# Will this change to a Trainium2 kernel pass its check?

The kernel runs 3 model parts in a row (ditxl, bertb, codegen350) on the 8 cores of one Trainium2 chip. It is written with Tile and Bass and kept as a source tree under src/, which a build step joins into one file. The check builds it, runs it in the instruction-level simulator with the race detector on, and compares the outputs with a reference. The source before the change passes.

## The change

~~~diff
--- a/src/bertb/layer.py
+++ b/src/bertb/layer.py
@@ -8,6 +8,7 @@
 DVE = "S0 S1 S2 T0 S3 T1 S4 T2 S5 T3 X0 T4 T5 X1"
 def run(c):
     loads.vectors(c)
+    codegen.early(c)
     qkv.values_sp(c)
     loads.late(c)
     codegen.run(c)
--- a/src/bertb/mlp.py
+++ b/src/bertb/mlp.py
@@ -1,9 +1,10 @@
 from concourse import mybir
 from src.common import exchange, norms
+from src.common.arena import BF
 from src.common.blocks import by_tiles, transposes
 from src.common.stream import landed
 from src.bertb import proj
-from src.bertb.config import EPS, HM, KT, MY_T
+from src.bertb.config import D, EPS, HM, KT, MY_T, T
 from src.bertb.loads import AT
 ALU, AF = mybir.AluOpType, mybir.ActivationFunctionType
 WIDE = 8 * MY_T
@@ -61,5 +62,7 @@
     g.wait_ge(s.bd_dve, 5)
     exchange.gather(c, a["bxT3_all"][:], a["bxT3"][:], s.rx_x3)
     g.wait_ge(s.rx_x3, exchange.PER_SEND)
-    exchange.gather(c, a["by_all"][:], a["by"][:], s.rx_y1)
+    exchange.gather_rows(c, y_all(c)[:, :], a["by"][:], s.rx_y1)
+def y_all(c):
+    return c.a.dram("by_dram", (T, D), BF)
 
--- a/src/bertb/plan.py
+++ b/src/bertb/plan.py
@@ -5,7 +5,7 @@
     "r1": [[("bw_up", (128, KT, HM * 128), BF)]],
     "r2": [[("bw_qkv", (128, 3, KT, D), BF)]],
     "r3": [[("bw_o", (128, KT, D), BF)]],
-    "r4": [[("by_all", (MY_T, 8, D), BF), ("bxT3_all", (128, 8, KT * MY_T), BF)]],
+    "r4": [[("bxT3_all", (128, 8, KT * MY_T), BF)]],
     "r6": [[("bw_down", (128, HM, D), BF)]],
     "kt": [[
         ("bkT_all", (128, 8, KT * MY_T), BF), ("bv_all", (128, 3, HEADS, E + 1), BF),
--- a/src/bertb/qkv.py
+++ b/src/bertb/qkv.py
@@ -55,7 +55,7 @@
     exchange.gather(c, a["bkT_all"][:], a["bkT"][:], s.rx_k)
     g.wait_ge(s.bq_dve, 4)
     g.wait_ge(s.b_pool, 1)
-    exchange.send(c, v_all(c)[:, :], a["bv"][:].rearrange("p h e -> p (h e)"), s.rx_v, repeat="R p f -> S (R p) f")
+    exchange.gather_rows(c, v_all(c)[:, :], a["bv"][:].rearrange("p h e -> p (h e)"), s.rx_v)
     g.wait_ge(s.rx_k, exchange.PER_SEND)
     g.wait_ge(s.bv_in, 16)
 def residual(c):
@@ -63,6 +63,6 @@
     g.wait_ge(*landed(c, AT["bbo"]))
     g.tensor_tensor(a["bx1"][:], a["dy"][0:MY_T, 0:D], a["bbo"][:], ALU.add).then_inc(s.b_pool, 1)
 def values_sp(c):
-    c.sp.wait_ge(c.s.rx_v, exchange.PER_SEND)
+    c.sp.wait_ge(c.s.rx_v, exchange.PER_SHARED)
     c.sp.dma_start(out=c.a["bv_all"][:], in_=v_all(c)[:, :].rearrange("(s p) (h e) -> p s h e", p=128, h=HEADS)).then_inc(c.s.bv_in, 16)
 
--- a/src/codegen350/layer.py
+++ b/src/codegen350/layer.py
@@ -1,14 +1,15 @@
-from src.codegen350 import attn, mlp, prep, qkv
+from src.codegen350 import attn, loads, mlp, qkv
 SENDS = 20
 def run(c):
+    loads.rows(c)
     qkv.pool(c)
+    mlp.rows_pool(c)
     mlp.pool(c)
     c.pool.wait_ge(c.s.tx, SENDS * c.pool.remote_dma_broadcast_local_sem_inc)
     qkv.pe(c)
     mlp.up_pe(c)
     attn.scores_pe(c)
     attn.values_pe(c)
-    mlp.rows_pe(c)
     mlp.down_pe(c)
     mlp.sum_pe(c)
     qkv.act(c)
--- a/src/codegen350/loads.py
+++ b/src/codegen350/loads.py
@@ -1,29 +1,34 @@
-from src.common.exchange import PER_SEND
+from src.bertb.mlp import y_all
+from src.common.exchange import PER_SEND, PER_SHARED
 from src.common.stream import issue
 from src.bertb.loads import LOADS as BEFORE
 from src.codegen350.config import B, HALF
-NAMES = ["k0", "k1", "cos", "sin", "wq", "wk", "wv", "up", "down", "o0", "o1", "bd", "v0", "v1"]
+NAMES = ["up", "down", "cos", "sin", "wq", "wk", "wv", "k0", "k1", "bd", "o0", "o1", "v0", "v1"]
 AT = {n: BEFORE + i for i, n in enumerate(NAMES)}
 LOADS = BEFORE + len(NAMES)
 def cache(c, name, out, past):
     for j in (0, 1):
         src = past[HALF * j : HALF * j + HALF].rearrange("b h (p s) e -> p (b h) (s e)", s=2)
         issue(c, AT[f"{name}{j}"], out[64 * j : 64 * j + 64].rearrange("p i h f -> p (i h) f"), src)
+def early(c):
+    issue(c, AT["up"], c.a["cw_up"][:], c.x["codegen350_w_up"][:, :].rearrange("(k p) c -> p k c", p=128))
 def run(c):
     a, x, s = c.a, c.x, c.s
-    c.sp.wait_ge(s.bs_pe, 1)
-    cache(c, "k", a["ck"], x["codegen350_k_past"])
+    issue(c, AT["down"], a["cw_down"][:], x["codegen350_w_down"][:, :].rearrange("(k p) c -> p k c", p=128))
     c.sp.wait_ge(s.bp_pe, 3)
     for n in ("cos", "sin"):
         issue(c, AT[n], a[f"c{n}"][:], x[f"codegen350_{n}"][0, :].partition_broadcast(128))
     for i, n in enumerate("qkv"):
         issue(c, AT[f"w{n}"], a["cw"][:, i, :, :], x[f"codegen350_w_{n}"][:, :].rearrange("(k p) c -> p k c", p=128))
-    issue(c, AT["up"], a["cw_up"][:], x["codegen350_w_up"][:, :].rearrange("(k p) c -> p k c", p=128))
-    issue(c, AT["down"], a["cw_down"][:], x["codegen350_w_down"][:, :].rearrange("(k p) c -> p k c", p=128))
-    for i in (0, 1):
-        issue(c, AT[f"o{i}"], a["cw_o"][64 * i : 64 * i + 64, :, :], x["codegen350_w_o"][:, :].rearrange("(h e) c -> e h c", h=2))
+    c.sp.wait_ge(s.bs_pe, 1)
+    cache(c, "k", a["ck"], x["codegen350_k_past"])
     issue(c, AT["bd"], a["cbd"][:], x["codegen350_b_down"][:].partition_broadcast(B))
     c.sp.wait_ge(s.bd_pe, 1)
     c.sp.wait_ge(s.rx_x3, PER_SEND)
+    for i in (0, 1):
+        issue(c, AT[f"o{i}"], a["cw_o"][64 * i : 64 * i + 64, :, :], x["codegen350_w_o"][:, :].rearrange("(h e) c -> e h c", h=2))
     cache(c, "v", a["cv"], x["codegen350_v_past"])
+def rows(c):
+    c.sp.wait_ge(c.s.rx_y1, PER_SHARED)
+    c.sp.dma_start(out=c.a["crows"][:], in_=y_all(c)[288:384, :]).then_inc(c.s.cx_in, 16)
 
--- a/src/codegen350/mlp.py
+++ b/src/codegen350/mlp.py
@@ -20,16 +20,12 @@
         bias = c.a["cols"][:, COL_UP + m : COL_UP + m + 1]
         last = c.act.activation(c.a["chidT"][:, m, :], c.a.bank(7)[:, B * m : B * m + B], AF.Gelu_apprx_tanh, bias=bias)
     last.then_inc(c.s.cu_act, 1)
-def rows_pe(c):
-    y, a = c.a["by_all"], c.a
-    c.pe.wait_ge(c.s.rx_y1, exchange.PER_SEND)
-    c.pe.wait_ge(c.s.cs_act, 1)
-    c.pe.wait_ge(c.s.cs_dve, 3)
-    for lo, hi, src in ((0, 512, 0), (512, 768, 512), (768, 1024, 0)):
-        ps = a.bank(4 + lo // 512)[0:B, lo % 512 : lo % 512 + hi - lo]
-        c.pe.matmul(ps, a["id_b"][0:48, 0:96], y[:, 6, src : src + hi - lo], start=True, stop=False)
-        last = c.pe.matmul(ps, a["shift"][0:48, :], y[:, 7, src : src + hi - lo], start=False, stop=True)
-    last.then_inc(c.s.cd_pe, 1)
+def rows_pool(c):
+    c.pool.wait_ge(c.s.cx_in, 16)
+    c.pool.wait_ge(*landed(c, AT["bd"]))
+    for lo, hi, src in ((0, 768, 0), (768, 1024, 0)):
+        last = c.pool.tensor_tensor(c.a["cx"][:, lo:hi], c.a["crows"][:, src : src + hi - lo], c.a["cbd"][:, lo:hi], ALU.add)
+    last.then_inc(c.s.cx_pool, 1)
 def down_pe(c):
     a = c.a
     for n in ("down", "o0", "o1"):
@@ -52,26 +48,22 @@
 def parts(c, n):
     return c.a["cpart"][:, 4 * n : 4 * n + 4, :].rearrange("p s f -> p (s f)"), c.a.bank(PARTS[n])[0:B, :]
 def act(c):
-    c.act.wait_ge(c.s.cd_pe, 3)
+    c.act.wait_ge(c.s.cd_pe, 2)
     c.act.copy(*parts(c, 1)).then_inc(c.s.cd_act, 1)
 def dve(c):
     a, v, s = c.a, c.dve, c.s
     v.wait_ge(s.cd_pe, 1)
-    v.wait_ge(*landed(c, AT["bd"]))
-    for n in (0, 1):
-        last = v.tensor_tensor(a["cx"][:, at(n)], a.bank(4 + n)[0:B, :], a["cbd"][:, at(n)], ALU.add)
-    last.then_inc(s.cd_dve, 1)
-    v.wait_ge(s.cd_pe, 2)
     v.tensor_copy(*parts(c, 0)).then_inc(s.cd_dve, 1)
-    v.wait_ge(s.cd_pe, 4)
+    v.wait_ge(s.cd_pe, 3)
     v.tensor_copy(a["cslice"][:], a.bank(6)[0:B, 0:128]).then_inc(s.cd_dve, 1)
+    v.wait_ge(s.cx_pool, 1)
     v.wait_ge(s.rx_sum, exchange.PER_SEND)
     v.tensor_tensor(a["cy"][:], a["call"][:].rearrange("p r f -> p (r f)"), a["cx"][:], ALU.add).then_inc(s.cd_dve, 1)
 def pool(c):
     a, s, g = c.a, c.s, c.pool
-    g.wait_ge(s.cd_dve, 2)
+    g.wait_ge(s.cd_dve, 1)
     g.wait_ge(s.cd_act, 1)
     exchange.all_to_all(c, a["crecv"][:], a["cpart"][:], s.rx_part)
-    g.wait_ge(s.cd_dve, 3)
+    g.wait_ge(s.cd_dve, 2)
     exchange.gather(c, a["call"][:], a["cslice"][:], s.rx_sum)
 
--- a/src/codegen350/plan.py
+++ b/src/codegen350/plan.py
@@ -4,9 +4,9 @@
     "r1": [[("ckT", (128, GROUPS, 128), BF), ("crot", (128, 4, 32, 16), F32), ("cwq2", (128, 2, KT, 128), BF)]],
     "r2": [[("ck", (128, HALF, 2, 128), BF)]],
     "r3": [[("cw", (128, 3, KT, 128), BF), ("ccos", (128, 16), BF), ("csin", (128, 16), BF)]],
-    "r5": [[("dy_all_stays", (128, 9216), BF), ("cbd", (B, D), BF)]],
+    "r4": [[("bxT3_stays", (128, 2304), BF), ("crows", (B, 768), BF), ("cbd", (B, D), BF)]],
+    "r5": [[("cw_up", (128, KT, 512), BF), ("cw_down", (128, HM, D), BF), ("cw_o", (128, 2, D), BF)]],
     "r6": [[("cv", (128, HALF, 2, 128), BF)]],
-    "kt": [[("cw_up", (128, KT, 512), BF), ("cw_down", (128, HM, D), BF), ("cw_o", (128, 2, D), BF)]],
     "act": [[
         ("chT", (128, KT, B), BF), 
         ("cqb", (128, 2, 2, HALF, 2), BF), ("cprod", (128, 2, 2, HALF), F32), ("cs", (128, 2, GROUPS), F32),
--- a/src/common/arena.py
+++ b/src/common/arena.py
@@ -35,7 +35,7 @@
         return self.made[name]
     def dram(self, name, shape, dtype):
         if name not in self.made:
-            self.made[name] = self.nc.dram_tensor(name, list(shape), dtype)
+            self.made[name] = self.nc.dram_tensor(name, list(shape), dtype, addr_space="Shared")
         self.used[name] = self.made[name]
         return self.made[name]
     def bank(self, i, n=1):
--- a/src/common/exchange.py
+++ b/src/common/exchange.py
@@ -1,17 +1,11 @@
 PER_SEND = 16
+PER_SHARED = 32
 def send(c, out, src, rx, **how):
     return c.pool.remote_dma_broadcast_einops(out, src, rx, c.s.tx, **how)
 def gather(c, out, src, rx):
     return send(c, out, src, rx, repeat="R p f -> S p R f")
 def all_to_all(c, out, src, rx):
     return send(c, out, src, rx, rearrange="R p S f -> S p R f")
-WORLD = [list(range(8))]
-def tile_broadcast(tc, out, src, **how):
-    with tc.collective(replica_groups=WORLD, shared_outs=[out], sems=1) as cc:
-        inc = cc.remote_dma_broadcast_einops(out, src, remote_sem=cc.sems[0], **how)
-        cc.wait_inc(cc.sems[0], inc, acquire=[out])
-def tile_gather(tc, out, src):
-    tile_broadcast(tc, out, src, repeat="R p f -> S p R f")
-def tile_all_to_all(tc, out, src):
-    tile_broadcast(tc, out, src, rearrange="R p S f -> S p R f")
+def gather_rows(c, out, src, rx):
+    return send(c, out, src, rx, repeat="R p f -> S (R p) f")
 
--- a/src/common/order.py
+++ b/src/common/order.py
@@ -16,7 +16,7 @@
         for n in ("pe", "act", "dve", "pool"):
             done[getattr(c.s, f"end_{name}_{n}"), 1] = used
         for n, key in late.items():
-            done[key] = [c.a[n][:]]
+            done[key] = [c.a.made[n][:]]
 class Sems:
     def __init__(self, tc):
         self.__dict__["tc"] = tc
--- a/src/ditxl/mlp.py
+++ b/src/ditxl/mlp.py
@@ -1,8 +1,9 @@
 from concourse import mybir
 from src.common import exchange
+from src.common.arena import BF
 from src.common.blocks import warm
 from src.common.stream import landed
-from src.ditxl.config import CHUNK, COL_UP, HT, KT, MY_T
+from src.ditxl.config import CHUNK, COL_UP, D, HT, KT, MY_T, T
 from src.ditxl.loads import AT
 ALU, AF = mybir.AluOpType, mybir.ActivationFunctionType
 DOWN = (4, 5, 6, 7, 0, 1)
@@ -96,7 +97,9 @@
         c.dve.drain()
         c.dve.tensor_tensor(c.a["dy"][:, at(n)], c.a["dtmp"][:], c.a["dx1"][:, at(n)], ALU.add).then_inc(c.s.f_dve, 1)
         c.dve.drain()
+def y_all(c):
+    return c.a.dram("dy_dram", (T, D), BF)
 def y_send(c):
     c.pool.wait_ge(c.s.f_dve, 3)
-    exchange.gather(c, c.a["dy_all"][:], c.a["dy"][:], c.s.rx_y)
+    exchange.gather_rows(c, y_all(c)[:, :], c.a["dy"][:], c.s.rx_y)
 
--- a/src/ditxl/plan.py
+++ b/src/ditxl/plan.py
@@ -5,7 +5,7 @@
     "r2": [[("dx", (128, 6, D), BF), ("dhT", (128, KT, T), BF)]],
     "r3": [[("dw_qkv", (128, KT, 3, MY_E), BF)]],
     "r4": [[("dw_o", (128, KT, D), BF)], [("drecv", (MY_T, 8, D), BF)]],
-    "r5": [[("dw_up", (128, KT, HID), BF), ("dw_down", (128, 5, D), BF)], [("dy_all", (MY_T, 8, D), BF)]],
+    "r5": [[("dw_up", (128, KT, HID), BF), ("dw_down", (128, 5, D), BF)]],
     "r6": [
         [("dqk", (72, 2, 2, T), BF), ("dv", (128, 6, 2, E + 1), BF), ("dpT", (128, 2, 6, T), BF), ("dp", (128, 4, T), BF)],
         [("dh2_all", (128, 8, KT * MY_T), BF), ("dhidT", (128, 5, T), BF), ("dsend", (128, 6, D), BF)],
--- a/src/schedule.py
+++ b/src/schedule.py
@@ -4,7 +4,7 @@
 from src.codegen350.plan import PLAN as CODEGEN350
 from src.common import consts
 from src.common.arena import Arena
-from src.common.exchange import PER_SEND
+from src.common.exchange import PER_SHARED
 from src.common.order import Ctx, section
 from src.ditxl import layer as ditxl
 from src.ditxl.plan import PLAN as DITXL
@@ -14,13 +14,14 @@
     c = Ctx(tc, a, ins)
     with section(c, "ditxl"):
         ditxl.run(c)
-    with section(c, "bertb", late=[(c.s.rx_y, PER_SEND, "dy_all"), (c.s.rx_y1, PER_SEND, "by_all")]):
+    late = [(c.s.rx_y, PER_SHARED, "dy_dram"), (c.s.rx_y1, PER_SHARED, "by_dram")]
+    with section(c, "bertb", late=late):
         bertb.run(c)
-    y = outs[0]
-    nc.sync.dma_start(out=y[384:768, :].rearrange("(r i) d -> i r d", i=48), in_=a["dy_all"][0:48, :, :])
-    nc.sync.dma_start(out=y[0:384, :].rearrange("(r i) d -> i r d", i=48), in_=a["dy_all"][48:96, :, :])
+    y, by_owner = outs[0], a.made["dy_dram"][:, :].rearrange("(r h i) d -> h r i d", r=8, h=2)
+    for half, lo in ((0, 384), (1, 0)):
+        nc.sync.dma_start(out=y[lo : lo + 384, :].rearrange("(r i) d -> r i d", i=48), in_=by_owner[half])
     with section(c, "codegen350"):
         codegen350.run(c)
-    nc.sync.dma_start(out=outs[1][:, :].rearrange("(r i) d -> i r d", i=48), in_=a["by_all"][:])
+    nc.sync.dma_start(out=outs[1][:, :], in_=a.made["by_dram"][:, :])
     nc.sync.dma_start(out=outs[2][:, :], in_=a["cy"][:])
 
~~~

## Review

The diff's hunk in src/common/order.py replaces c.a[n][:] by c.a.made[n][:] in the late part of section, and src/schedule.py now passes dy_dram and by_dram as late names. Starting from that hunk: what does section wait for at its end, which accesses does it attach to which semaphore, and how are semaphores handed out?

~~~text
$ cat -n src/common/order.py | sed -n '1,60p'
1	from contextlib import contextmanager
2	def steps(c, order, table):
3	    for step in order.split():
4	        f = table[step[0]]
5	        f(c, int(step[1:])) if step[1:] else f(c)
6	@contextmanager
7	def section(c, name, late=()):
8	    done = {}
9	    c.a.used.clear()
10	    with c.tc.tile_critical(name=name, done=done):
11	        yield
12	        for n, engine in (("pe", c.pe), ("act", c.act), ("dve", c.dve), ("pool", c.pool)):
13	            engine.drain().then_inc(getattr(c.s, f"end_{name}_{n}"), 1)
14	        late = {n: (sem, count) for sem, count, n in late}
15	        used = [t[:] for n, t in c.a.used.items() if n not in late] + [c.a.psum[:]]
16	        for n in ("pe", "act", "dve", "pool"):
17	            done[getattr(c.s, f"end_{name}_{n}"), 1] = used
18	        for n, key in late.items():
19	            done[key] = [c.a[n][:]]
20	class Sems:
21	    def __init__(self, tc):
22	        self.__dict__["tc"] = tc
23	    def __getattr__(self, name):
24	        self.__dict__[name] = self.tc.alloc_semaphore(f"k_{name}", fresh=name.startswith("rx"))
25	        return self.__dict__[name]
26	class Ctx:
27	    def __init__(self, tc, arena, ins):
28	        self.tc, self.nc, self.a, self.x = tc, tc.nc, arena, ins
29	        self.pe, self.act, self.dve, self.pool, self.sp = tc.nc.tensor, tc.nc.scalar, tc.nc.vector, tc.nc.gpsimd, tc.nc.sync
30	        self.s = Sems(tc)
31	        self.ring = [getattr(self.s, f"load{i}") for i in range(24)]
~~~

The diff's hunk in src/common/arena.py turns dram tensors into Shared ones; the unchanged line after it records them in used. From that hunk: how does the arena place the regions r4, r5 and kt, and what does used contain?

~~~text
$ cat -n src/common/arena.py | sed -n '1,60p'
1	from concourse import mybir
2	BF, F32 = mybir.dt.bfloat16, mybir.dt.float32
3	SIZE = {BF: 2, F32: 4}
4	BANK = 512
5	FIRST = 16512
6	SIZES = {"const": 8192, "r1": 36864, "r2": 27648, "r3": 9216, "r4": 20736, "r5": 21888, "r6": 36864, "act": 30720, "kt": 20480}
7	REGIONS, _at = {}, FIRST
8	for _name, _bytes in SIZES.items():
9	    REGIONS[_name] = (_at, _bytes)
10	    _at += _bytes
11	class Arena:
12	    def __init__(self, nc, plans):
13	        self.nc, self.where, self.made, self.used = nc, {}, {}, {}
14	        for plan in plans:
15	            for region, tenants in plan.items():
16	                base, size = REGIONS[region]
17	                for tenant in tenants:
18	                    at = 0
19	                    for name, shape, dtype in tenant:
20	                        assert name not in self.where, name
21	                        self.where[name] = (base + at, shape, dtype)
22	                        n = SIZE[dtype]
23	                        for d in shape[1:]:
24	                            n *= d
25	                        at += -(-n // 32) * 32
26	                    assert at <= size, (region, [t[0] for t in tenant], at, size)
27	        slab = nc.alloc_sbuf_tensor("arena", [128, sum(SIZES.values()) // 2], BF)
28	        assert nc.sbuf_base <= FIRST + sum(SIZES.values()) + 32, (nc.sbuf_base, slab)
29	        self.psum = nc.alloc_psum_tensor("psum", [128, 8 * BANK], F32)
30	    def __getitem__(self, name):
31	        if name not in self.made:
32	            offset, shape, dtype = self.where[name]
33	            self.made[name] = self.nc.alloc_sbuf_tensor_at(name, list(shape), dtype, offset=offset)
34	        self.used[name] = self.made[name]
35	        return self.made[name]
36	    def dram(self, name, shape, dtype):
37	        if name not in self.made:
38	            self.made[name] = self.nc.dram_tensor(name, list(shape), dtype)
39	        self.used[name] = self.made[name]
40	        return self.made[name]
41	    def bank(self, i, n=1):
42	        return self.psum[:, i * BANK : (i + n) * BANK]
43	    def bank16(self, i, n=1):
44	        return self.bank(i, n).bitcast(BF)
~~~

Lines 13 to 19 of src/common/order.py attach used tiles, late ones excepted, to the end semaphores; lines 8 to 26 of src/common/arena.py overlay tenants per region without tracking lifetimes. The diff reorders NAMES and the issues in src/codegen350/loads.py through issue and landed of src/common/stream.py. How do those assign ring semaphores, and does issue order have to match AT?

~~~text
$ cat -n src/common/stream.py | sed -n '1,40p'
1	def landed(c, i):
2	    return c.ring[i % len(c.ring)], 16 * (i // len(c.ring) + 1)
3	def issue(c, i, out, src):
4	    r = len(c.ring)
5	    if i >= r:
6	        c.sp.wait_ge(c.ring[i % r], 16 * (i // r))
7	    c.sp.dma_start(out=out, in_=src).then_inc(c.ring[i % r], 16)
~~~

src/common/arena.py lines 6 to 10 give r4 20736 bytes and r5 21888 bytes, and nothing there guards reuse of bytes inside a section. The diff adds reads of crows and cbd on the pool engine in src/codegen350/mlp.py. From its hunks: which waits and counts of cd_pe, cs_act, cs_dve stand in down_pe, sum_pe and the neighbours that lost rows_pe?

~~~text
$ cat -n src/codegen350/mlp.py | sed -n '1,78p'
1	from concourse import mybir
2	from src.common import exchange
3	from src.common.blocks import by_tiles
4	from src.common.stream import landed
5	from src.codegen350.config import B, COL_UP, D, HM, KT
6	from src.codegen350.loads import AT
7	AF, ALU = mybir.ActivationFunctionType, mybir.AluOpType
8	WIDE = 512
9	PARTS = (2, 3)
10	def at(n):
11	    return slice(WIDE * n, WIDE * n + WIDE)
12	def up_pe(c):
13	    c.pe.wait_ge(*landed(c, AT["up"]))
14	    c.pe.wait_ge(c.s.cj_dve, 1)
15	    outs = [c.a.bank(7)[:, B * m : B * m + B] for m in range(HM)]
16	    by_tiles(c.nc, outs, lambda m, k: c.a["cw_up"][:, k, 128 * m : 128 * m + 128], lambda m, k: c.a["chT"][:, k, :], KT).then_inc(c.s.cu_pe, 1)
17	def up_act(c):
18	    c.act.wait_ge(c.s.cu_pe, 1)
19	    for m in range(HM):
20	        bias = c.a["cols"][:, COL_UP + m : COL_UP + m + 1]
21	        last = c.act.activation(c.a["chidT"][:, m, :], c.a.bank(7)[:, B * m : B * m + B], AF.Gelu_apprx_tanh, bias=bias)
22	    last.then_inc(c.s.cu_act, 1)
23	def rows_pe(c):
24	    y, a = c.a["by_all"], c.a
25	    c.pe.wait_ge(c.s.rx_y1, exchange.PER_SEND)
26	    c.pe.wait_ge(c.s.cs_act, 1)
27	    c.pe.wait_ge(c.s.cs_dve, 3)
28	    for lo, hi, src in ((0, 512, 0), (512, 768, 512), (768, 1024, 0)):
29	        ps = a.bank(4 + lo // 512)[0:B, lo % 512 : lo % 512 + hi - lo]
30	        c.pe.matmul(ps, a["id_b"][0:48, 0:96], y[:, 6, src : src + hi - lo], start=True, stop=False)
31	        last = c.pe.matmul(ps, a["shift"][0:48, :], y[:, 7, src : src + hi - lo], start=False, stop=True)
32	    last.then_inc(c.s.cd_pe, 1)
33	def down_pe(c):
34	    a = c.a
35	    for n in ("down", "o0", "o1"):
36	        c.pe.wait_ge(*landed(c, AT[n]))
37	    c.pe.wait_ge(c.s.cu_act, 1)
38	    for n in (0, 1):
39	        for m in range(HM):
40	            c.pe.matmul(a.bank(PARTS[n])[0:B, :], a["chidT"][:, m, :], a["cw_down"][:, m, at(n)], start=m == 0, stop=False)
41	    c.pe.wait_ge(c.s.cv_dve, 3)
42	    for n in (0, 1):
43	        for h in (0, 1):
44	            last = c.pe.matmul(a.bank(PARTS[n])[0:B, :], a["cmixT"][:, h, :], a["cw_o"][:, h, at(n)], start=False, stop=h == 1)
45	        last.then_inc(c.s.cd_pe, 1)
46	def sum_pe(c):
47	    c.pe.wait_ge(c.s.rx_part, exchange.PER_SEND)
48	    ps = c.a.bank(6)[0:B, 0:128]
49	    for r in range(8):
50	        last = c.pe.matmul(ps, c.a["id_b"][0:B, 0:B], c.a["crecv"][:, r, :], start=r == 0, stop=r == 7)
51	    last.then_inc(c.s.cd_pe, 1)
52	def parts(c, n):
53	    return c.a["cpart"][:, 4 * n : 4 * n + 4, :].rearrange("p s f -> p (s f)"), c.a.bank(PARTS[n])[0:B, :]
54	def act(c):
55	    c.act.wait_ge(c.s.cd_pe, 3)
56	    c.act.copy(*parts(c, 1)).then_inc(c.s.cd_act, 1)
57	def dve(c):
58	    a, v, s = c.a, c.dve, c.s
59	    v.wait_ge(s.cd_pe, 1)
60	    v.wait_ge(*landed(c, AT["bd"]))
61	    for n in (0, 1):
62	        last = v.tensor_tensor(a["cx"][:, at(n)], a.bank(4 + n)[0:B, :], a["cbd"][:, at(n)], ALU.add)
63	    last.then_inc(s.cd_dve, 1)
64	    v.wait_ge(s.cd_pe, 2)
65	    v.tensor_copy(*parts(c, 0)).then_inc(s.cd_dve, 1)
66	    v.wait_ge(s.cd_pe, 4)
67	    v.tensor_copy(a["cslice"][:], a.bank(6)[0:B, 0:128]).then_inc(s.cd_dve, 1)
68	    v.wait_ge(s.rx_sum, exchange.PER_SEND)
69	    v.tensor_tensor(a["cy"][:], a["call"][:].rearrange("p r f -> p (r f)"), a["cx"][:], ALU.add).then_inc(s.cd_dve, 1)
70	def pool(c):
71	    a, s, g = c.a, c.s, c.pool
72	    g.wait_ge(s.cd_dve, 2)
73	    g.wait_ge(s.cd_act, 1)
74	    exchange.all_to_all(c, a["crecv"][:], a["cpart"][:], s.rx_part)
75	    g.wait_ge(s.cd_dve, 3)
76	    exchange.gather(c, a["call"][:], a["cslice"][:], s.rx_sum)
~~~

Lines 3 to 7 of src/common/stream.py put load i on ring slot i modulo 24, after load i-24; src/codegen350/mlp.py lines 26 and 27 made PE await cs_act and cs_dve before banks 2 and 3 (lines 9, 40). The diff sets PER_SHARED to 32 for Shared DRAM. Where does the library decide a broadcast's destinations and increments for such tensors?

~~~text
$ grep -rnE 'def remote_dma_broadcast|remote_dma_broadcast_local_sem_inc|[Ss]hared_outs|addr_space.*Shared|is_shared' lib/concourse
(library or docs, not printed)
~~~

The listing did not yet show destinations or increments for Shared tensors; lib/concourse/bass.py line 811 is where it defines remote_dma_broadcast_einops, which src/common/exchange.py of the diff calls with repeat. For a Shared DRAM output: which cores write, and which semaphores are raised and by how much?

~~~text
$ cat -n lib/concourse/bass.py | sed -n '784,862p'
(library or docs, not printed)
~~~

Those lines wrap the two access patterns and pass the call to the parent class, so destinations and increments were not shown; still open are the count of 32, banks 2 and 3, the bytes of r4 and r5, and load order. What do the docs say of increments when a broadcast writes a Shared destination, the tensor type set in src/common/arena.py by the diff?

~~~text
$ grep -rnE '(Shared|shared).*(\b32\b|\b16\b|increment|remote_sem|semaphore|both cores|twice|one of the pair|each core)|(\b32\b|increment|remote_sem|both cores|twice).*(Shared|shared (DRAM|HBM|out))' docs
(library or docs, not printed)
~~~

Those docs lines did not show how many increments a Shared destination brings, so the count of 32 stays open. Next is the dropped guard: src/codegen350/mlp.py lines 26 and 27 ordered banks 2 to 5 behind cs_act and cs_dve, and the diff's layer.py hunk calls attn.scores_pe and attn.values_pe ahead of down_pe. Which banks do these use, who reads them, and what do they await?

~~~text
$ cat -n src/codegen350/attn.py | sed -n '1,80p'
1	from concourse import mybir
2	from src.common.blocks import transposes
3	from src.common.stream import landed
4	from src.codegen350.config import B, GROUPS, HALF
5	from src.codegen350.loads import AT
6	from src.codegen350.prep import FILLS, ON_DVE
7	ALU, AF, X = mybir.AluOpType, mybir.ActivationFunctionType, mybir.AxisListType
8	def turned(c):
9	    return c.a.bank(4)[0:GROUPS, 0:256].rearrange("p (s j b) -> p s j b", s=2, j=2)
10	def new(c):
11	    return c.a.bank(5)[0:GROUPS, 256:258]
12	def scores_pe(c):
13	    a, pe = c.a, c.pe
14	    pe.wait_ge(c.s.ck_act, FILLS - len(ON_DVE))
15	    pe.wait_ge(c.s.ck_dve, len(ON_DVE))
16	    pe.wait_ge(c.s.cj_dve, 2)
17	    ps = a.bank(3)[:, 0 : 4 * GROUPS].rearrange("p (g c) -> p g c", c=4)
18	    for g in range(GROUPS):
19	        last = pe.matmul(ps[:, g, :], a["ckT"][:, g, :], a["cqb"][:, g // HALF, :, g % HALF, :], start=True, stop=True)
20	    last.then_inc(c.s.cs_pe, 1)
21	    pe.wait_ge(c.s.cj_dve, 3)
22	    for j in (0, 1):
23	        last = pe.matmul(new(c)[:, j : j + 1], a["cprod"][:, j].rearrange("p h i -> p (h i)"), a["ones_f"][:], start=True, stop=True)
24	    last.then_inc(c.s.cs_pe, 1)
25	    pe.wait_ge(c.s.cs_dve, 1)
26	    transposes(c.nc, a.bank(4)[0:GROUPS, 0:256], [a["cs"][:, s, :] for s in (0, 1)], a["id_f"]).then_inc(c.s.cs_pe, 1)
27	def softmax_dve(c):
28	    a, v, s = c.a, c.dve, c.s
29	    v.wait_ge(s.cs_pe, 1)
30	    ps, out = a.bank(3)[:, 0 : 4 * GROUPS].rearrange("p (g c) -> p g c", c=4), a["cs"][:].rearrange("p s g -> p g s")
31	    for j in (0, 1):
32	        at = slice(64 * j, 64 * j + 64)
33	        last = v.tensor_copy(out[at], ps[at, :, 2 * j : 2 * j + 2])
34	    last.then_inc(s.cs_dve, 1)
35	    nmax, rinv = a["cnmax"], a["crinv"]
36	    v.wait_ge(s.cs_pe, 3)
37	    v.reduce_max(nmax[:], turned(c).rearrange("p s j b -> p j s b"), X.XY, negate=True)
38	    v.drain()
39	    v.scalar_tensor_tensor(nmax[:], new(c), -1.0, nmax[:], op0=ALU.mult, op1=ALU.min).then_inc(s.cs_dve, 1)
40	    v.drain()
41	    v.tensor_tensor(a["cnew"][:], new(c), nmax[:], ALU.add).then_inc(s.cs_dve, 1)
42	    v.wait_ge(s.cs_act, 2)
43	    v.tensor_tensor(a["csum"][:], a["csum"][:], a["cnew"][:], ALU.add)
44	    v.drain()
45	    v.reciprocal(rinv[:], a["csum"][:])
46	    v.drain()
47	    for j in (0, 1):
48	        last = v.tensor_scalar(a["cp"][:, :, j, :], a["cp"][:, :, j, :], rinv[:, j : j + 1], None, op0=ALU.mult)
49	    last.then_inc(s.cs_dve, 1)
50	    v.tensor_tensor(a["cnew"][:], a["cnew"][:], rinv[:], ALU.mult)
51	    v.drain()
52	    for j in (0, 1):
53	        last = v.tensor_scalar(a["cnew_rows"][:, j, :], a["mask48"][:], a["cnew"][:, j : j + 1], None, op0=ALU.mult)
54	    last.then_inc(s.cs_dve, 1)
55	def softmax_act(c):
56	    a, s = c.a, c.s
57	    c.act.wait_ge(s.cs_dve, 2)
58	    for j in (0, 1):
59	        last = c.act.activation(a["cp"][:, :, j, :], turned(c)[:, :, j, :], AF.Exp, bias=a["cnmax"][:, j : j + 1], accum_out=a["csum"][:, j : j + 1])
60	    last.then_inc(s.cs_act, 1)
61	    c.act.wait_ge(s.cs_dve, 3)
62	    c.act.activation(a["cnew"][:], a["cnew"][:], AF.Exp).then_inc(s.cs_act, 1)
63	def back(c):
64	    return c.a.bank16(6)[:, 0 : 2 * GROUPS].rearrange("p (s g) -> p s g", s=2)
65	def values_pe(c):
66	    a, pe, s = c.a, c.pe, c.s
67	    pe.wait_ge(s.cs_dve, 4)
68	    pe.wait_ge(s.cj_act, 1)
69	    for i in (0, 1):
70	        last = pe.transpose(back(c)[:, i, :], a["cp"][:, i].rearrange("p j b -> p (j b)"), a["id_b"][0:GROUPS, 0:GROUPS])
71	    last.then_inc(s.cv_pe, 1)
72	    pe.wait_ge(s.cs_dve, 5)
73	    rows = a["cnew_rows"][:].rearrange("p j i -> p (j i)")
74	    pe.matmul(a.bank(7)[:, 0:B], a["hsel"][:], rows, start=True, stop=True).then_inc(s.cv_pe, 1)
75	    pe.wait_ge(s.cv_dve, 1)
76	    for j in (0, 1):
77	        pe.wait_ge(*landed(c, AT[f"v{j}"]))
78	    ps = a.bank(0)[:, 0 : 4 * GROUPS].rearrange("p (g c) -> p g c", c=4)
79	    for g in range(GROUPS):
80	        last = pe.matmul(ps[:, g, :], a["cv"][:, g % HALF, g // HALF, :], a["cpb"][:, :, g, :], start=True, stop=True)
~~~

attn.py answers the bank question: values_pe, ahead of down_pe on PE, awaits cs_dve 4 and 5 (lines 67, 72), which follow the readers of banks 3, 4, 5 (lines 33, 37, 39, 41, 59). Open: leftover users of by_all and dy_all, of the prep import, renumbered counts, load indices, r5 tenants and the bytes of cx. Where does src name them?

~~~text
$ grep -rnE '"r5"|\b[bd]y_all\b|prep\.|cx_in|cx_pool|cd_dve|cd_pe, 4|LOADS =|NAMES =|AT = |"cx"|loads\.(early|late|vectors|run)|\bkt\b' src
src/ditxl/mlp.py:101:    exchange.gather(c, c.a["dy_all"][:], c.a["dy"][:], c.s.rx_y)
src/ditxl/plan.py:8:    "r5": [[("dw_up", (128, KT, HID), BF), ("dw_down", (128, 5, D), BF)], [("dy_all", (MY_T, 8, D), BF)]],
src/ditxl/plan.py:13:    "kt": [[("dg_rep", (128, 18, MY_T), BF), ("dgap", (128, 576), BF),
src/ditxl/loads.py:5:NAMES = ["x3", "cond", "cond16", "mod", "mod16", "x4", *ROWS, "x5", "x0", "x1", "x2", "wq", "wk", "wv", "mod_b", "mod16_b", "bv"]
src/ditxl/loads.py:7:AT = {n: i for i, n in enumerate(NAMES)}
src/ditxl/loads.py:8:LOADS = len(NAMES)
src/schedule.py:17:    with section(c, "bertb", late=[(c.s.rx_y, PER_SEND, "dy_all"), (c.s.rx_y1, PER_SEND, "by_all")]):
src/schedule.py:20:    nc.sync.dma_start(out=y[384:768, :].rearrange("(r i) d -> i r d", i=48), in_=a["dy_all"][0:48, :, :])
src/schedule.py:21:    nc.sync.dma_start(out=y[0:384, :].rearrange("(r i) d -> i r d", i=48), in_=a["dy_all"][48:96, :, :])
src/schedule.py:24:    nc.sync.dma_start(out=outs[1][:, :].rearrange("(r i) d -> i r d", i=48), in_=a["by_all"][:])
src/common/arena.py:6:SIZES = {"const": 8192, "r1": 36864, "r2": 27648, "r3": 9216, "r4": 20736, "r5": 21888, "r6": 36864, "act": 30720, "kt": 20480}
src/bertb/layer.py:10:    loads.vectors(c)
src/bertb/layer.py:12:    loads.late(c)
src/bertb/layer.py:18:    prep.turn(c, c.pool, 0, c.s.ct_pool)
src/bertb/layer.py:19:    prep.twice(c)
src/bertb/layer.py:28:    prep.keys_pe(c, range(0, 6))
src/bertb/layer.py:30:    prep.keys_pe(c, range(6, 12))
src/bertb/layer.py:35:    prep.keys_out(c, (0, 1, 2, 3, 4, 5, 6, 8, 10))
src/bertb/layer.py:40:    prep.turn(c, c.dve, 1, c.s.ct_dve)
src/bertb/layer.py:42:    prep.keys_out(c, prep.ON_DVE)
src/bertb/mlp.py:64:    exchange.gather(c, a["by_all"][:], a["by"][:], s.rx_y1)
src/bertb/plan.py:8:    "r4": [[("by_all", (MY_T, 8, D), BF), ("bxT3_all", (128, 8, KT * MY_T), BF)]],
src/bertb/plan.py:10:    "kt": [[
src/bertb/loads.py:6:NAMES = ["q", "k", "v", "o", "up", *VECTORS, "down"]
src/bertb/loads.py:7:AT = {n: BEFORE + i for i, n in enumerate(NAMES)}
src/bertb/loads.py:8:LOADS = BEFORE + len(NAMES)
src/codegen350/mlp.py:24:    y, a = c.a["by_all"], c.a
src/codegen350/mlp.py:62:        last = v.tensor_tensor(a["cx"][:, at(n)], a.bank(4 + n)[0:B, :], a["cbd"][:, at(n)], ALU.add)
src/codegen350/mlp.py:63:    last.then_inc(s.cd_dve, 1)
src/codegen350/mlp.py:65:    v.tensor_copy(*parts(c, 0)).then_inc(s.cd_dve, 1)
src/codegen350/mlp.py:66:    v.wait_ge(s.cd_pe, 4)
src/codegen350/mlp.py:67:    v.tensor_copy(a["cslice"][:], a.bank(6)[0:B, 0:128]).then_inc(s.cd_dve, 1)
src/codegen350/mlp.py:69:    v.tensor_tensor(a["cy"][:], a["call"][:].rearrange("p r f -> p (r f)"), a["cx"][:], ALU.add).then_inc(s.cd_dve, 1)
src/codegen350/mlp.py:72:    g.wait_ge(s.cd_dve, 2)
src/codegen350/mlp.py:75:    g.wait_ge(s.cd_dve, 3)
src/codegen350/plan.py:7:    "r5": [[("dy_all_stays", (128, 9216), BF), ("cbd", (B, D), BF)]],
src/codegen350/plan.py:9:    "kt": [[("cw_up", (128, KT, 512), BF), ("cw_down", (128, HM, D), BF), ("cw_o", (128, 2, D), BF)]],
src/codegen350/plan.py:17:        ("cx", (B, D), F32), ("cy", (B, D), BF),
src/codegen350/loads.py:5:NAMES = ["k0", "k1", "cos", "sin", "wq", "wk", "wv", "up", "down", "o0", "o1", "bd", "v0", "v1"]
src/codegen350/loads.py:6:AT = {n: BEFORE + i for i, n in enumerate(NAMES)}
(41 lines in all)
~~~

No prep. use remains outside src/bertb/layer.py, the diff replaces each printed by_all and dy_all line, and the printed cd_dve counts match its renumbering; "r5" has tenants in src/ditxl/plan.py and src/codegen350/plan.py alone. Still open: line 17 of src/codegen350/plan.py declares cx, now written earlier. Which tenants there share bytes with cx?

~~~text
$ cat -n src/codegen350/plan.py | sed -n '1,40p'
1	from src.codegen350.config import B, D, GROUPS, HALF, HM, KT
2	from src.common.arena import BF, F32
3	PLAN = {
4	    "r1": [[("ckT", (128, GROUPS, 128), BF), ("crot", (128, 4, 32, 16), F32), ("cwq2", (128, 2, KT, 128), BF)]],
5	    "r2": [[("ck", (128, HALF, 2, 128), BF)]],
6	    "r3": [[("cw", (128, 3, KT, 128), BF), ("ccos", (128, 16), BF), ("csin", (128, 16), BF)]],
7	    "r5": [[("dy_all_stays", (128, 9216), BF), ("cbd", (B, D), BF)]],
8	    "r6": [[("cv", (128, HALF, 2, 128), BF)]],
9	    "kt": [[("cw_up", (128, KT, 512), BF), ("cw_down", (128, HM, D), BF), ("cw_o", (128, 2, D), BF)]],
10	    "act": [[
11	        ("chT", (128, KT, B), BF), 
12	        ("cqb", (128, 2, 2, HALF, 2), BF), ("cprod", (128, 2, 2, HALF), F32), ("cs", (128, 2, GROUPS), F32),
13	        ("cnmax", (GROUPS, 2), F32), ("cnew", (GROUPS, 2), F32), ("csum", (GROUPS, 2), F32), ("crinv", (GROUPS, 2), F32),
14	        ("cp", (GROUPS, 2, 2, 64), BF), ("cpb", (128, 2, GROUPS, 2), BF), ("cnew_rows", (GROUPS, 2, HALF), F32),
15	        ("cnew_v", (128, B), F32), ("cvn", (128, B), F32), ("cmixT", (128, 2, B), BF), ("chidT", (128, HM, B), BF), ("cpart", (B, 8, 128), BF),
16	        ("crecv", (B, 8, 128), BF), ("cslice", (B, 128), F32), ("call", (B, 8, 128), F32), 
17	        ("cx", (B, D), F32), ("cy", (B, D), BF),
18	    ]],
19	}
~~~

All codegen350 act tensors are one tenant (lines 10 to 18), so cx shares bytes with none of its own section; sums for r4 and r5 lack printed KT, HM and D, yet arena.py line 26 asserts fit. Open: early issues load BEFORE+0 ahead of loads.late. Per src/bertb/loads.py, lines 6 to 8 of which were printed, does load BEFORE-24 precede it, and what does SP await?

~~~text
$ cat -n src/bertb/loads.py | sed -n '1,45p'
1	from src.common.exchange import PER_SEND
2	from src.common.stream import issue
3	from src.bertb.config import MY_T
4	from src.bertb.plan import VECTORS
5	from src.ditxl.loads import LOADS as BEFORE
6	NAMES = ["q", "k", "v", "o", "up", *VECTORS, "down"]
7	AT = {n: BEFORE + i for i, n in enumerate(NAMES)}
8	LOADS = BEFORE + len(NAMES)
9	KEYS = dict(zip(VECTORS, ("b_v", "b_o", "g_a", "b_a", "b_down", "g_m", "b_m")))
10	def early(c):
11	    w = {n: c.x[f"bertb_w_{n}"][:, :].rearrange("(k p) c -> p k c", p=128) for n in ("q", "k", "v", "o", "up")}
12	    c.sp.wait_ge(c.s.q_pe, 10)
13	    c.sp.wait_ge(c.s.rx_mix, 2 * PER_SEND)
14	    for i, n in enumerate("qkv"):
15	        issue(c, AT[n], c.a["bw_qkv"][:, i, :, :], w[n])
16	    c.sp.wait_ge(c.s.m_pe, 3)
17	    c.sp.wait_ge(c.s.rx_h2c, PER_SEND)
18	    issue(c, AT["o"], c.a["bw_o"][:], w["o"])
19	    issue(c, AT["up"], c.a["bw_up"][:], w["up"])
20	def vectors(c):
21	    for n in VECTORS:
22	        issue(c, AT[n], c.a[n][:], c.x[f"bertb_{KEYS[n]}"][:].partition_broadcast(MY_T))
23	def late(c):
24	    c.sp.wait_ge(c.s.rx_k, PER_SEND)
25	    issue(c, AT["down"], c.a["bw_down"][:], c.x["bertb_w_down"][:, :].rearrange("(k p) c -> p k c", p=128))
~~~

src/bertb/loads.py lines 6 and 9 give thirteen bertb names, so load BEFORE-24 belongs to ditxl, whose loads precede: no ring deadlock at early; late awaits rx_k after it. Still open is the count of 32 for Shared destinations. What does lib/concourse say of remote semaphore increments into Shared memory?

~~~text
$ grep -rnE 'remote.?sem.*(\b16\b|\b32\b|[Ss]hared|doubl|twice)|[Ss]hared.*(remote.?sem|sem_inc|increments)|\b32\b.*([Ss]hared|increments)|increments.*(\b32\b|[Ss]hared)|[Ss]hared.*(doubl|twice|both cores|both halves)' lib/concourse
(library or docs, not printed)
~~~

Those lines did not show how many increments a Shared destination brings; the 32 stays open. Closed by read lines: banks, cd counts, act bytes, ring order. Also open: src/codegen350/loads.py now issues k0 and k1 behind bp_pe 3, and the place of prep.keys_pe on PE (src/bertb/layer.py lines 28, 30) against bp_pe was not read. Does the changed kernel pass?

## Verdict

1. The change moves both gathered outputs to Shared DRAM, loads 96 rows into crows, forms cx on pool, and moves cw_up, cw_down and cw_o to r5.
2. Banks: rows_pe awaited cs_act 1 and cs_dve 3. Now attn.py lines 67 and 72 make PE await cs_dve 4 and 5 before down_pe; DVE line 42 awaits cs_act 2, so the printed readers of banks 3 to 5 are done. Closed.
3. Counts: mlp.py lines 41 to 51 give cd_pe 1, 2, 3 after the removal; the new waits of 2 and 3, and cd_dve 1 and 2, agree. Closed.
4. Bytes: cx lies in one act tenant (plan.py lines 10 to 18). r5 has printed tenants of ditxl and codegen350 alone. The early load relies on the ditxl section's end, order.py lines 12 to 17; how SP waits at entry was not read. Open, likely safe.
5. Ring: bertb has thirteen loads, so BEFORE-24 is a ditxl load. Closed.
6. Late outputs: order.py line 19 still ties them to rx_y and rx_y1; rows awaits rx_y1, and pool awaits cx_in.
7. Open: the 32 increments for Shared memory, and k0 and k1 behind bp_pe 3, which would deadlock if keys_pe stood before that signal on PE. The second weighs most; the keys likely follow the output projection. On balance the kernel likely passes.

Forecast: passes.

## The check

~~~text
tile_stack_ditxl_bertb_codegen350.py: 37 modules, 1602 lines
Relative error of output 0 in the simulator: 2.482e-03
Relative error of output 1 in the simulator: 4.501e-03
Relative error of output 2 in the simulator: 6.041e-03
1 passed
~~~

## What the pass rests on

The changed kernel passed, so the 32 increments for Shared destinations and the SP queue order held in the run, though no line read showed why. The count of 32 replaces 16 on reads of Shared DRAM. Which lines of src use PER_SHARED or the semaphores rx_v, rx_y and rx_y1, so that a smaller count touches known waits?

~~~text
$ grep -rnE 'PER_SHARED|rx_v\b|rx_y\b|rx_y1\b' src
src/ditxl/mlp.py:104:    exchange.gather_rows(c, y_all(c)[:, :], c.a["dy"][:], c.s.rx_y)
src/schedule.py:7:from src.common.exchange import PER_SHARED
src/schedule.py:17:    late = [(c.s.rx_y, PER_SHARED, "dy_dram"), (c.s.rx_y1, PER_SHARED, "by_dram")]
src/common/exchange.py:2:PER_SHARED = 32
src/bertb/mlp.py:65:    exchange.gather_rows(c, y_all(c)[:, :], a["by"][:], s.rx_y1)
src/bertb/qkv.py:58:    exchange.gather_rows(c, v_all(c)[:, :], a["bv"][:].rearrange("p h e -> p (h e)"), s.rx_v)
src/bertb/qkv.py:66:    c.sp.wait_ge(c.s.rx_v, exchange.PER_SHARED)
src/codegen350/loads.py:2:from src.common.exchange import PER_SEND, PER_SHARED
src/codegen350/loads.py:32:    c.sp.wait_ge(c.s.rx_y1, PER_SHARED)
~~~

The printed lines answer it: PER_SHARED is awaited at src/bertb/qkv.py line 66, src/codegen350/loads.py line 32 and, through late, src/schedule.py line 17. Line 66 is the plainest, as the load of bv_all reads the Shared tensor directly after it. Does a run with half the count at that wait fail, and with which error?

The wait for rx_v at src/bertb/qkv.py line 66 stands directly before the SP load that copies the whole Shared value tensor into bv_all. The changed kernel awaits 32 increments there. If every gather_rows round into Shared memory brings 32, a wait for 16 can be met by some of the writers while other rows are still on their way, so the load is not ordered after all the remote writes. The race detector should then report a race on rx_v or on the value tensor.

~~~diff
--- a/src/bertb/qkv.py
+++ b/src/bertb/qkv.py
@@ -63,6 +63,6 @@
     g.wait_ge(*landed(c, AT["bbo"]))
     g.tensor_tensor(a["bx1"][:], a["dy"][0:MY_T, 0:D], a["bbo"][:], ALU.add).then_inc(s.b_pool, 1)
 def values_sp(c):
-    c.sp.wait_ge(c.s.rx_v, exchange.PER_SHARED)
+    c.sp.wait_ge(c.s.rx_v, exchange.PER_SEND)
     c.sp.dma_start(out=c.a["bv_all"][:], in_=v_all(c)[:, :].rearrange("(s p) (h e) -> p s h e", p=128, h=HEADS)).then_inc(c.s.bv_in, 16)
 
~~~

The build should succeed and the run should fail in the race detector, likely as a semaphore race on rx_v because different increments can meet a wait for 16, otherwise as a data race on the Shared value tensor.

~~~text
tile_stack_ditxl_bertb_codegen350.py: 37 modules, 1602 lines
E   concourse.bass_interp.WorkerRaceCondition: Worker process crashed during simulation: 5 (exit code 1), 6 (exit code 1), 7 (exit code 1)
E   Worker 5 raised bass_rust.SemaphoreRace: SP (I-1666) waits for semaphore $176 k_rx_v >= 16, which can be met by core 4 (I-1719) (incremented it to 4), core 5 (I-1719) (incremented it to 8), core 6 (I-1719) (incremented it to 12), core 3 (I-1719) (incremented it to 16) and also by core 6 (I-1719) (incremented it to 12), core 3 (I-1719) (incremented it to 16), core 0 (I-1719) (incremented it to 20), core 2 (I-1719) (incremented it to 24): on hardware the wait may pass after either.
E   (The other workers' errors are in this exception's `raised`, and on stderr.)
1 failed
~~~

## Why

The change makes the value, ditxl and bertb gathers write Shared DRAM, and PER_SHARED in src/common/exchange.py sets the awaited count to 32. At src/bertb/qkv.py line 66, SP awaits rx_v at that count just before loading bv_all. With 32 the kernel passed; with 16 at this line alone, worker 5 raised SemaphoreRace: the printed increments were 4 per core, so different sets of cores could meet the wait, while eight cores at that rate come to 32. The runs do not isolate the same count for rx_y and rx_y1, the removal of rows_pe, the move to r5, or placing k0 and k1 behind bp_pe 3.

In this kernel the rx_v wait held at 16 before the value tensor became Shared and at 32 afterwards, while 16 on the Shared tensor failed.

Read before the verdict: src/common/order.py:1-60, src/common/arena.py:1-60, src/common/stream.py:1-40, src/codegen350/mlp.py:1-78, lib/concourse/bass.py:784-862, src/codegen350/attn.py:1-80, src/codegen350/plan.py:1-40, src/bertb/loads.py:1-45.
